# Will this change to a Trainium2 kernel pass its check?

The kernel runs 3 model parts in a row (siglip, confl, internlm) on the 8 cores of one Trainium2 chip. It is written with Tile and Bass and kept as a source tree under src/, which a build step joins into one file. The check builds it, runs it in the instruction-level simulator with the race detector on, and compares the outputs with a reference. The source before the change passes.

## The change

~~~diff
--- /dev/null
+++ b/src/common/order.py
@@ -0,0 +1,7 @@
+def sems(e, stage, *names):
+    return [e.tc.alloc_semaphore(f"{stage}_{n}") for n in names]
+def aps(*tensors):
+    return [t[:] for t in tensors]
+def banks(e, *numbers):
+    return [e.A.bank[b][:] for b in numbers]
+
--- a/src/siglip/norm_in.py
+++ b/src/siglip/norm_in.py
@@ -1,25 +1,56 @@
 from concourse import mybir
+from src.common.order import aps, banks, sems
 from src.siglip.config import EPS, K
 OP, AF = mybir.AluOpType, mybir.ActivationFunctionType
 def norm_in(e):
     nc, s, A = e.nc, e.sg, e.A
-    st = s.small[:, 0:18].rearrange("p (a b) -> p a b", a=3)
-    for t in range(4):
-        mv, rstd, nmr = s.small[:, 20 + 4 * t : 22 + 4 * t], s.small[:, 22 + 4 * t : 23 + 4 * t], s.small[:, 23 + 4 * t : 24 + 4 * t]
+    dv, po, ac, pe = sems(e, "sg_in", "dv", "po", "ac", "pe")
+    def stat(t):
+        st = s.small[:, 18 * (t % 2) : 18 * (t % 2) + 18].rearrange("p (a b) -> p a b", a=3)
         for j in range(3):
-            nc.vector.bn_stats(st[:, j, :], s.xin[:, t, j * 384 : (j + 1) * 384])
-        nc.vector.bn_aggr(mv, s.small[:, 0:18])
-        nc.vector.tensor_scalar(rstd, mv[:, 1:2], EPS, None, op0=OP.add)
-        nc.gpsimd.tensor_tensor(rstd, rstd, e.c.mhalf[:, 0:1], OP.pow)
-        nc.vector.scalar_tensor_tensor(nmr, mv[:, 0:1], -1.0, rstd, op0=OP.mult, op1=OP.mult)
-        nc.scalar.activation(s.xn[:, t, :], s.xin[:, t, :], AF.Identity, bias=nmr, scale=rstd)
-    for k in range(K):
-        ps = A.bf(k % 4, 4, 128)
+            op = nc.vector.bn_stats(st[:, j, :], s.xin[:, t, j * 384 : (j + 1) * 384])
+        op.then_inc(dv, 1)
+    def col(t, n):
+        return s.small[:, 40 + 4 * t + n : 41 + 4 * t + n]
+    done = {
+        (dv, 4 * 4 + 5): aps(s.xin, s.small, s.cols, s.hT),
+        (ac, 4 + 4): aps(s.xn, s.hT, s.xin, s.small, s.cols),
+        (po, 4): aps(e.c.mhalf, s.small),
+        (pe, 5): aps(s.xn, e.c.ident_b),
+    }
+    done[(dv, 4 * 4 + 5)] += banks(e, 0, 1, 2, 3, 4)
+    done[(ac, 4 + 4)] += banks(e, 0, 1, 2, 3, 4)
+    with e.tc.tile_critical(done=done):
+        stat(0)
         for t in range(4):
-            nc.tensor.transpose(ps[:, t, :], s.xn[:, t, k * 128 : (k + 1) * 128], e.c.ident_b[:])
-        src, g, b = ps.rearrange("p t f -> p (t f)"), s.cols[:, k : k + 1], s.cols[:, 9 + k : 10 + k]
-        if k % 2:
-            nc.scalar.activation(s.hT[:, k, :], src, AF.Identity, bias=b, scale=g)
-        else:
-            nc.vector.tensor_scalar(s.hT[:, k, :], src, g, b, op0=OP.mult, op1=OP.add)
+            mv = s.small[:, 40 + 4 * t : 42 + 4 * t]
+            nc.vector.wait_ge(dv, 4 * t + 1)
+            nc.vector.bn_aggr(mv, s.small[:, 18 * (t % 2) : 18 * (t % 2) + 18]).then_inc(dv, 1)
+            nc.vector.wait_ge(dv, 4 * t + 2)
+            nc.vector.tensor_scalar(col(t, 2), col(t, 1), EPS, None, op0=OP.add).then_inc(dv, 1)
+            nc.gpsimd.wait_ge(dv, 4 * t + 3)
+            nc.gpsimd.tensor_tensor(col(t, 3), col(t, 2), e.c.mhalf[:, 0:1], OP.pow).then_inc(po, 1)
+            if t < 3:
+                st = s.small[:, 18 * ((t + 1) % 2) : 18 * ((t + 1) % 2) + 18].rearrange("p (a b) -> p a b", a=3)
+                for j in range(3):
+                    nc.vector.bn_stats(st[:, j, :], s.xin[:, t + 1, j * 384 : (j + 1) * 384])
+            nc.vector.wait_ge(po, t + 1)
+            nc.vector.scalar_tensor_tensor(col(t, 2), col(t, 0), -1.0, col(t, 3), op0=OP.mult, op1=OP.mult).then_inc(dv, 2 if t < 3 else 1)
+            nc.scalar.wait_ge(dv, 4 * t + 4)
+            nc.scalar.activation(s.xn[:, t, :], s.xin[:, t, :], AF.Identity, bias=col(t, 2), scale=col(t, 3)).then_inc(ac, 1)
+            nc.tensor.wait_ge(ac, t + 1)
+            for k in range(K):
+                ps = A.bf(k // 2, 2, 4, 128)[:, k % 2, t, :]
+                op = nc.tensor.transpose(ps, s.xn[:, t, k * 128 : (k + 1) * 128], e.c.ident_b[:])
+                if t == 3 and (k % 2 or k == K - 1):
+                    op.then_inc(pe, 1)
+        for k in range(K):
+            src = A.bf(k // 2, 2, 512)[:, k % 2, :]
+            g, b = s.cols[:, k : k + 1], s.cols[:, 9 + k : 10 + k]
+            if k % 2:
+                nc.scalar.wait_ge(pe, k // 2 + 1)
+                nc.scalar.activation(s.hT[:, k, :], src, AF.Identity, bias=b, scale=g).then_inc(ac, 1)
+            else:
+                nc.vector.wait_ge(pe, k // 2 + 1)
+                nc.vector.tensor_scalar(s.hT[:, k, :], src, g, b, op0=OP.mult, op1=OP.add).then_inc(dv, 1)
 
~~~

## Review

The diff rewrites norm_in with hand-placed semaphores inside a tile_critical and names s.small, s.xin, s.xn, s.hT, s.cols and the banks through A.bf. Where in src/ are these allocated, and what are their shapes, and who else uses bank or tile_critical?

~~~text
$ grep -rnE 'norm_in|small|\bxin\b|\.xn\b|tile_critical|\.bank\b|def bf|mhalf|\bcols\b' src
src/schedule.py:3:from src.siglip import attn as sg_attn, ffn as sg_ffn, load as sg_load, norm_in, proj as sg_proj, qkv as sg_qkv
src/schedule.py:9:    norm_in.norm_in(e)
src/internlm/attn.py:13:    new, mx, nm, total, d = (s.small[:, a : a + 2] for a in (8, 10, 12, 14, 16))
src/internlm/plan.py:4:    "cols": (CONST + 5952, [128, 16], F32),
src/internlm/plan.py:13:    "small": (ACT + 4096, [128, 128], F32),
src/internlm/load.py:5:    consts.columns(nc, e.c, e.A.bf(7, 128), s.cols, s.rows, 16)
src/internlm/qkv.py:6:    ssq = s.small[0:64, 0:2]
src/internlm/qkv.py:8:        nc.scalar.activation(s.xn[:, r, :], y1[:, 6 + r, :], AF.Square, accum_out=ssq[:, r : r + 1])
src/internlm/qkv.py:10:    nc.gpsimd.tensor_tensor(ssq, ssq, e.c.mhalf[0:64, 0:2], OP.pow)
src/internlm/qkv.py:13:        nc.vector.tensor_scalar(s.xn[:, r, :], y1[:, 6 + r, :], ssq[:, r : r + 1], None, op0=OP.mult)
src/internlm/qkv.py:17:            nc.tensor.transpose(ps[:, k, r, :], s.xn[:, r, k * 128 : (k + 1) * 128], e.c.ident_b[0:64, 0:64])
src/internlm/qkv.py:19:        g = s.cols[:, 8 * half : 8 * half + 8].unsqueeze(2).to_broadcast([128, 8, 128])
src/internlm/qkv.py:35:    nc.vector.tensor_reduce(s.small[:, 8:10], s.t1[:, 0:2, :], axis=mybir.AxisListType.X, op=OP.add)
src/common/norm.py:17:    nc.gpsimd.tensor_tensor(rs, rs, c.mhalf[:, 0:W], OP.pow)
src/common/arena.py:22:        self.bank = [nc.alloc_psum_tensor(f"bank{i}", [128, 512], F32) for i in range(8)]
src/common/arena.py:31:        return view(self.bank[b][:], shape)
src/common/arena.py:32:    def bf(self, b, *shape):
src/common/arena.py:33:        return view(self.bank[b][:].bitcast(BF), shape)
src/common/consts.py:11:    "mhalf": (CONST + 5632, [128, 80], F32),
src/common/consts.py:20:    nc.gpsimd.memset(c.mhalf[:], -0.5)
src/common/consts.py:32:def columns(nc, c, psum, cols, rows, n):
src/common/consts.py:34:    nc.vector.tensor_copy(cols[:, 0:n], psum[:, 0:n])
src/confl/attn.py:9:    attn.scores(nc, e.c, e.A, q, k, SCALE, PAD, s.P, s.PT, s.small[:, 0:8], [0, 1, 2], [3, 4])
src/confl/attn.py:10:    den = s.small[:, 16:32].rearrange("p (s h) -> p s h", s=8)
src/confl/plan.py:9:    "cols": (CONST + 2432, [128, 128], F32),
src/confl/plan.py:44:    "small": (ACT + 19904, [128, 128], F32),
src/confl/conv.py:21:    for i, cols in enumerate((slice(0, PAD), slice(PAD + W, WW))):
src/confl/conv.py:22:        nc.vector.tensor_scalar(s.u[:, :, cols], s.u[:, :, cols], e.c.edge[:, i : i + 1], None, op0=OP.mult)
src/confl/ffn.py:7:    return s.cols[:, COL[name] : COL[name] + n]
src/confl/load.py:9:    consts.columns(nc, e.c, e.A.bf(7, 128), s.cols, s.rows, 128)
src/siglip/proj.py:6:    proj.turn(e.nc, e.c, e.A, e.sg.xo[:], K, W, e.sg.cols[:, 18:27], e.sg.xb, 5)
src/siglip/proj.py:9:    proj.turn(nc, e.c, e.A, s.mixr[:].rearrange("p r f -> p (r f)"), K, W, s.cols[:, 54:63], s.mixT, 0)
src/siglip/proj.py:13:    norm.ln_columns(nc, e.c, e.A, s.x1[:], K, W, s.cols[:, 27:36], s.cols[:, 36:45], EPS, s.h, s.cen[:], s.sq[:], s.rs[:, 0:W], [4, 5])
src/siglip/proj.py:15:    nc.vector.tensor_tensor(s.xb[:], s.x1[:], s.cols[:, 45:54].unsqueeze(2).to_broadcast([128, K, W]), OP.add)
src/siglip/norm_in.py:4:def norm_in(e):
src/siglip/norm_in.py:6:    st = s.small[:, 0:18].rearrange("p (a b) -> p a b", a=3)
src/siglip/norm_in.py:8:        mv, rstd, nmr = s.small[:, 20 + 4 * t : 22 + 4 * t], s.small[:, 22 + 4 * t : 23 + 4 * t], s.small[:, 23 + 4 * t : 24 + 4 * t]
src/siglip/norm_in.py:10:            nc.vector.bn_stats(st[:, j, :], s.xin[:, t, j * 384 : (j + 1) * 384])
src/siglip/norm_in.py:11:        nc.vector.bn_aggr(mv, s.small[:, 0:18])
src/siglip/norm_in.py:13:        nc.gpsimd.tensor_tensor(rstd, rstd, e.c.mhalf[:, 0:1], OP.pow)
(52 lines in all)
~~~

The grep placed the banks at src/common/arena.py:22 and the bf view at lines 32-33, and showed no tile_critical in src before the change; it did not show siglip's own plan. What does the arena's view do with a shape smaller than the bank, and how are tiles placed?

~~~text
$ cat -n src/common/arena.py | sed -n '1,60p'
1	from concourse import mybir
2	BF, F32 = mybir.dt.bfloat16, mybir.dt.float32
3	SIZE = {BF: 2, F32: 4}
4	BASE = 16512
5	TOTAL = 212_800
6	CONST = 0
7	W_A = 6144
8	W_B = 55872
9	W_C = 72256
10	KT = 96832
11	MID = 129600
12	ACT = 160320
13	def nbytes(shape, dtype):
14	    n = SIZE[dtype]
15	    for d in shape[1:]:
16	        n *= d
17	    return n
18	class Arena:
19	    def __init__(self, nc):
20	        self.nc, self.placed = nc, {}
21	        self.slab = nc.alloc_sbuf_tensor("slab", [128, TOTAL + 32], mybir.dt.uint8)
22	        self.bank = [nc.alloc_psum_tensor(f"bank{i}", [128, 512], F32) for i in range(8)]
23	    def place(self, name, shape, dtype, offset):
24	        end = offset + nbytes(shape, dtype)
25	        assert offset % 32 == 0 and end <= TOTAL, (name, offset, end)
26	        self.placed[name] = (offset, end)
27	        return self.nc.alloc_sbuf_tensor_at(name, list(shape), dtype, offset=BASE + offset)
28	    def place_all(self, plan, prefix=""):
29	        return Placed({k: self.place(prefix + k, s, d, o) for k, (o, s, d) in plan.items()})
30	    def f32(self, b, *shape):
31	        return view(self.bank[b][:], shape)
32	    def bf(self, b, *shape):
33	        return view(self.bank[b][:].bitcast(BF), shape)
34	class Placed:
35	    def __init__(self, tensors):
36	        self.__dict__.update(tensors)
37	def view(ap, shape):
38	    n = 1
39	    for d in shape:
40	        n *= d
41	    ap = ap[:, 0:n]
42	    if len(shape) == 1:
43	        return ap
44	    names = "abcd"[: len(shape)]
45	    return ap.rearrange(f"p ({' '.join(names)}) -> p {' '.join(names)}", **dict(zip(names, shape)))
~~~

The first grep, capped at 40 of 52 lines, did not reach siglip's plan, while the diff uses s.small up to column 55, s.xin, s.xn and s.hT. Where does src/siglip place its tiles, and which lines touch them?

~~~text
$ grep -rnE 'ACT|CONST|WEIGHT|EPS|^K|xin|small|\bhT\b|\bxn\b|"cols"' src/siglip
src/siglip/proj.py:3:from src.siglip.config import EPS, K, W
src/siglip/proj.py:13:    norm.ln_columns(nc, e.c, e.A, s.x1[:], K, W, s.cols[:, 27:36], s.cols[:, 36:45], EPS, s.h, s.cen[:], s.sq[:], s.rs[:, 0:W], [4, 5])
src/siglip/config.py:3:EPS, SCALE = 1e-6, 0.11785113
src/siglip/norm_in.py:2:from src.siglip.config import EPS, K
src/siglip/norm_in.py:6:    st = s.small[:, 0:18].rearrange("p (a b) -> p a b", a=3)
src/siglip/norm_in.py:8:        mv, rstd, nmr = s.small[:, 20 + 4 * t : 22 + 4 * t], s.small[:, 22 + 4 * t : 23 + 4 * t], s.small[:, 23 + 4 * t : 24 + 4 * t]
src/siglip/norm_in.py:10:            nc.vector.bn_stats(st[:, j, :], s.xin[:, t, j * 384 : (j + 1) * 384])
src/siglip/norm_in.py:11:        nc.vector.bn_aggr(mv, s.small[:, 0:18])
src/siglip/norm_in.py:12:        nc.vector.tensor_scalar(rstd, mv[:, 1:2], EPS, None, op0=OP.add)
src/siglip/norm_in.py:15:        nc.scalar.activation(s.xn[:, t, :], s.xin[:, t, :], AF.Identity, bias=nmr, scale=rstd)
src/siglip/norm_in.py:19:            nc.tensor.transpose(ps[:, t, :], s.xn[:, t, k * 128 : (k + 1) * 128], e.c.ident_b[:])
src/siglip/norm_in.py:22:            nc.scalar.activation(s.hT[:, k, :], src, AF.Identity, bias=b, scale=g)
src/siglip/norm_in.py:24:            nc.vector.tensor_scalar(s.hT[:, k, :], src, g, b, op0=OP.mult, op1=OP.add)
src/siglip/attn.py:7:    attn.scores(e.nc, e.c, e.A, q, k, SCALE, 0, s.P, s.PT, s.small[:, 40:48], [0, 1, 2], [3, 4])
src/siglip/attn.py:8:    den = s.small[:, 64:80].rearrange("p (s h) -> p s h", s=8)
src/siglip/plan.py:1:from src.common.arena import ACT, BF, CONST, F32, MID, W_A
src/siglip/plan.py:5:    "cols": (CONST + 1824, [128, 72], F32),
src/siglip/plan.py:6:    "rs": (CONST + 2112, [128, 80], F32),
src/siglip/plan.py:11:    "xin": (ACT, [128, 4, 1152], BF),
src/siglip/plan.py:12:    "xn": (ACT + 9216, [128, 4, 1152], BF),
src/siglip/plan.py:13:    "hT": (ACT + 18432, [128, K, 512], BF),
src/siglip/plan.py:14:    "qk": (ACT + 27648, [128, 4, 512], BF),
src/siglip/plan.py:15:    "v": (ACT + 31744, [128, 4, 2, 73], BF),
src/siglip/plan.py:16:    "P": (ACT + 32928, [128, 2, 512], BF),
src/siglip/plan.py:17:    "PT": (ACT + 34976, [128, 2, 4, 512], BF),
src/siglip/plan.py:18:    "small": (ACT + 43168, [128, 128], F32),
src/siglip/plan.py:19:    "mixs": (ACT + 44416, [64, 8, 144], BF),
src/siglip/plan.py:20:    "mixr": (ACT + 46720, [64, 8, 144], BF),
src/siglip/plan.py:21:    "xo": (ACT + 49024, [64, 1152], BF),
src/siglip/plan.py:22:    "mixT": (ACT + 51328, [128, K, W], BF),
src/siglip/plan.py:23:    "x1": (ACT, [128, K, W], F32),
src/siglip/plan.py:24:    "xb": (ACT + 2304, [128, K, W], F32),
src/siglip/plan.py:25:    "cen": (ACT + 4608, [128, K, W], F32),
src/siglip/plan.py:26:    "sq": (ACT + 6912, [128, K, W], BF),
src/siglip/plan.py:27:    "h": (ACT + 8064, [128, K, W], BF),
src/siglip/plan.py:28:    "hall": (ACT + 9216, [128, 8, K * W], BF),
src/siglip/plan.py:29:    "hid": (ACT + 18432, [128, 5, 512], BF),
src/siglip/plan.py:30:    "send0": (ACT + 27648, [128, 8, 192], BF),
src/siglip/plan.py:31:    "send1": (ACT + 30720, [128, 8, 192], BF),
src/siglip/plan.py:32:    "send2": (ACT + 33792, [128, 8, 192], BF),
(48 lines in all)
~~~

The first grep showed tile_critical nowhere in the unchanged src, yet the change depends on its done argument, mapping semaphore and count to access patterns. Where in the library are tile_critical and its done argument defined?

~~~text
$ grep -rnE 'tile_critical|\bdone\b' lib/concourse
(library or docs, not printed)
~~~

The arena lines show banks of 512 F32, so bf(b, 2, 4, 128) takes all 1024 BF columns; view cuts nothing wrongly. Plan lines give small 128 columns. The library search pointed to tile_rust.pyi:849. What must done contain, and what does tile_critical wait for at entry and exit?

~~~text
$ cat -n lib/concourse/tile_rust.pyi | sed -n '845,915p'
(library or docs, not printed)
~~~

The stub gives the signature of tile_critical with done as a map from semaphore and count to access patterns, but no entry or exit semantics. What do the docs say of tile_critical, its done argument, entry waits, and a same-engine read after write?

~~~text
$ grep -rnE 'tile_critical|done=|wait_critical_data_deps|same engine|own engine|bn_stats' docs
(library or docs, not printed)
~~~

The docs search pointed to docs/trainium-docs/programming-models/02-tile.md lines 118 to 160, which say that the body is raw even within one engine. Does done cover memory by tensor or by address, and what does a tensor's listed count have to include?

~~~text
$ cat -n docs/trainium-docs/programming-models/02-tile.md | sed -n '114,180p'
(library or docs, not printed)
~~~

02-tile.md lines 147-171 showed that the body has to add exactly the largest value listed for a semaphore: dv gives 1 + 4*2 + 3*2 + 1 + 5 = 21, as listed. Line 163 refuses listed memory that is not a tile if it overlaps a pool or a tensor that is no alias of it, and arena.py:21 has slab beneath the placements. How does alloc_sbuf_tensor_at treat an enclosing tensor?

~~~text
$ grep -rnE 'alloc_sbuf_tensor_at|not its alias|shares bytes' lib/concourse
(library or docs, not printed)
~~~

A second open question: lines 118 and 169 leave order in one engine to the body, and the bn_stats writes are covered by a later instruction's increment. Do the docs say that an engine's instructions finish in order?

~~~text
$ grep -rnE 'in order|in-order|out of order|race detector|alloc_sbuf_tensor_at|overlapping allocation' docs/trainium-docs
(library or docs, not printed)
~~~

02-tile.md line 323 advises placing aliases inside an SBUF tensor that is not used otherwise and stays open for the whole context, so slab is likely no obstacle. 02-psum.md line 206 guards PSUM by bank: in the change DVE (k=0) and Activation (k=1) read bank 0 after one pe count, unordered. Are two reads of one bank a conflict too?

~~~text
$ cat -n docs/trainium-docs/memories/02-psum.md | sed -n '176,225p'
(library or docs, not printed)
~~~

02-psum.md lines 187-206 answered that two reads do collide: Vector and Scalar reading one bank and quadrant without an order is an error, whatever the bytes, and the race detector enforces it. By 02-tile.md line 118, Tile adds no wait between the body's instructions. Does the check report this conflict on banks 0 to 3?

## Verdict

1. The change replaces Tile's ordering in norm_in with a tile_critical body and semaphores dv, ac, po, pe, and packs two k blocks into each of PSUM banks 0 to 3 (bank k // 2; bank 4 holds k = 8 alone).
2. Before, neighbouring k used different banks (k % 4), and Tile serialised accesses per bank (02-psum.md:206). Now Tile adds no waits between the body's instructions (02-tile.md:118).
3. Counts: dv is 1 + 4*2 + 3*2 + 1 + 5 = 21, ac is 4 + 4 = 8, po 4, pe 5; each equals the listed value. The diff has one engine incrementing each semaphore.
4. Statistics: columns 0-17 and 18-35 of small alternate, and the doubled increment on scalar_tensor_tensor comes behind the bn_stats in a strict FIFO queue (02-psum.md:210). Columns end at 56 of 128 (plan.py:18).
5. Edges: done lists xin, xn, small, cols, hT, mhalf, ident_b and banks 0-4; Tile orders the entry and exit (02-tile.md:153). The slab under the placements (arena.py:21) is likely unused otherwise, as 02-tile.md:323 asks of a tensor that encloses aliases.
6. Decisive: arena.py:22 gives a bank 512 F32, so k=0 and k=1 lie in bank 0. Vector's tensor_scalar (k=0) and Scalar's activation (k=1) both follow a body wait for pe >= 1, and the body has no wait between them. The same holds for banks 1, 2, 3. All 128 partitions are read, so quadrants coincide. 02-psum.md:187 and 206 make unordered reads by two engines a PsumBankConflict even on different bytes. The hazard should fire.

Forecast: data race.

## The check

~~~text
tile_stack_siglip_confl_internlm.py: 34 modules, 927 lines
E   concourse.bass_interp.WorkerRaceCondition: Worker process crashed during simulation: 1 (exit code 1), 2 (exit code 1), 3 (exit code 1), 4 (exit code 1), 5 (exit code 1), 6 (exit code 1), 7 (exit code 1), 8 (exit code 1)
E   Worker 1 raised bass_rust.PsumBankConflict: PSUM bank conflict (core 0): Activation READ(bank0) and the earlier DVE READ(bank0) both use PSUM bank 0, partitions 0-31, and nothing orders them: the earlier instruction is DVE instruction #30 and engine Activation is only synchronized with DVE instructions through #29. Two engines may not access one 2048-byte PSUM bank within the same 32-partition quadrant at the same time, reads included and whether or not their bytes overlap (here partitions 0-127 on DVE and 0-127 on Activation): the bank is one single-ported RAM per partition and the hardware does not arbitrate. On trn2 the NEFF runs to completion and NRT reports TRAINIUM_NC_ERROR_TYPE_PSUM_COLLISION (NRT_EXEC_COMPLETED_WITH_ERR, code 1004), a colliding read can return corrupted data and a colliding Activation or DVE write is mostly dropped; measured for every pairing of a PE write, an Activation read or write and a DVE read or write in one block, clean across quadrants and across banks. Order the two with a semaphore wait, or put them on different banks. (neuron-cc's scheduler fe
E   Prior Instruction I-362 : DVE TensorScalarPtr wait:S[DVE_88]>=5 out=[dt.bfloat16@timed_kernel/sg_hT_110_set:[[4608, 128], [1, 512]]] in=[dt.bfloat16@bank0_set:[[1024, 128], [1, 512]], dt.float32@timed_kernel/sg_cols_102_set:[[72, 128], [1, 1]], dt.float32@timed_kernel/sg_cols_102_set+9:[[72, 128], [1, 1]]] op0=AluOpType.mult reverse0=False op1=AluOpType.add reverse1=False apply_transpose=False is_tensor_scalar_addr=False is_scalar_tensor_tensor=False is_tensor_tensor_scan=False negate_second_output=False  update:S[sg_in_dv]++1 layer=timed_kernel
E   Current Instruction I-364 : ACT Activation wait:S[DVE_88]>=5 out=[dt.bfloat16@timed_kernel/sg_hT_110_set+512:[[4608, 128], [1, 512]]] in=[dt.bfloat16@bank0_set+512:[[1024, 128], [1, 512]], dt.float32@timed_kernel/sg_cols_102_set+10:[[72, 128], [1, 1]], dt.float32@timed_kernel/sg_cols_102_set+1:[[72, 128], [1, 1]], 0] func=ActivationFunctionType.Identity  update:S[sg_in_ac]++1 layer=timed_kernel
E   Prior READ AP: PhysicalAccessPattern(ap=[[1024, 128], [1, 512]], offset=0, dtype=dt.bfloat16, dynamic_ap_info=None, memref='bank0', memsetref='bank0_set', shape_register=None, bass_ap=None)
E   Current READ AP: PhysicalAccessPattern(ap=[[1024, 128], [1, 512]], offset=512, dtype=dt.bfloat16, dynamic_ap_info=None, memref='bank0', memsetref='bank0_set', shape_register=None, bass_ap=None)
E   Prior Instruction Traceback:
E     File "test_sim_stack_siglip_confl_internlm.py", line 1161, in test_tile_stack_siglip_confl_internlm
E       _rtest()
E     File "test_sim_stack_siglip_confl_internlm.py", line 867, in test_tile_stack_siglip_confl_internlm
E       _ret = tile_stack_siglip_confl_internlm_kernel(tc, ins, outs)
E     File "src/main.py:28, in tile_stack_siglip_confl_internlm_kernel
E       schedule__run(e)
E     File "src/schedule.py:9, in schedule__run
E       siglip_norm_in__norm_in(e)
E     File "src/siglip/norm_in.py:55, in siglip_norm_in__norm_in
E       nc.vector.tensor_scalar(s.hT[:, k, :], src, g, b, op0=siglip_norm_in__OP.mult, op1=siglip_norm_in__OP.add).then_inc(dv, 1)
E   Current Instruction Traceback:
E     File "test_sim_stack_siglip_confl_internlm.py", line 1161, in test_tile_stack_siglip_confl_internlm
E       _rtest()
E     File "test_sim_stack_siglip_confl_internlm.py", line 867, in test_tile_stack_siglip_confl_internlm
E       _ret = tile_stack_siglip_confl_internlm_kernel(tc, ins, outs)
E     File "src/main.py:28, in tile_stack_siglip_confl_internlm_kernel
E       schedule__run(e)
E     File "src/schedule.py:9, in schedule__run
E       siglip_norm_in__norm_in(e)
E     File "src/siglip/norm_in.py:52, in siglip_norm_in__norm_in
E       nc.scalar.activation(s.hT[:, k, :], src, siglip_norm_in__AF.Identity, bias=b, scale=g).then_inc(ac, 1)
E   (The other workers' errors are in this exception's `raised`, and on stderr.)
1 failed
~~~

## Finding the cause

The check reported the conflict on bank 0 between DVE I-362 and Activation I-364, as traced, from src/siglip/norm_in.py lines 55 and 52. Choosing the engine by k // 2 instead of k gives each bank one reading engine. Does that clear the conflict, with the listed counts unchanged?

The message is a PsumBankConflict on core 0: Activation I-364 (norm_in.py:52, k=1, BF offset 512) reads bank0 while the earlier DVE I-362 (norm_in.py:55, k=0, offset 0) also reads bank0, and nothing orders them. For even k below 8 the change places blocks k and k + 1 in one bank through A.bf(k // 2, 2, 512), but still picks the engine by k % 2, so the two halves of banks 0 to 3 go to different engines. At these reads the body has both engines wait for pe >= k // 2 + 1, which orders them behind the transposes and not with each other; the S[DVE_88]>=5 that both printed instructions carry does not order them with each other either. The previous code put neighbouring k in different banks (k % 4) and had Tile's ordering; between the instructions of the critical body Tile adds no waits. Two k in one bank, read by different engines with no wait between them, set it off.

~~~diff
--- a/src/siglip/norm_in.py
+++ b/src/siglip/norm_in.py
@@ -47,7 +47,7 @@
         for k in range(K):
             src = A.bf(k // 2, 2, 512)[:, k % 2, :]
             g, b = s.cols[:, k : k + 1], s.cols[:, 9 + k : 10 + k]
-            if k % 2:
+            if k // 2 % 2:
                 nc.scalar.wait_ge(pe, k // 2 + 1)
                 nc.scalar.activation(s.hT[:, k, :], src, AF.Identity, bias=b, scale=g).then_inc(ac, 1)
             else:
~~~

The check likely passes. DVE takes k = 0, 1, 4, 5, 8 (five dv increments) and Activation takes k = 2, 3, 6, 7 (four ac increments), so 21 and 8 in done stay true, and each bank is read by one engine after its pe count.

~~~text
tile_stack_siglip_confl_internlm.py: 34 modules, 927 lines
Relative error of output 0 in the simulator: 3.580e-03
Relative error of output 1 in the simulator: 4.733e-03
Relative error of output 2 in the simulator: 6.135e-03
1 passed
~~~

## Why

In src/siglip/norm_in.py the change puts k=0 and k=1 into PSUM bank 0 but picks the engine by k % 2. DVE reads k=0 and Activation reads k=1; the body has both wait for pe >= 1, and nothing orders the two reads. The check raised PsumBankConflict on bank0, DVE I-362 (line 55) against Activation I-364 (line 52), at different offsets. Picking the engine by k // 2 % 2, the one line changed, made the check pass. The runs do not separate the packing from the move into the body.

In these runs of norm_in, two engines reading halves of one bank with nothing ordering them failed, while the source before the change (bank k % 4, engine k % 2) and the version that passed, each with one reading engine per bank, held.

Read before the verdict: src/common/arena.py:1-60, lib/concourse/tile_rust.pyi:845-915, docs/trainium-docs/programming-models/02-tile.md:114-180, docs/trainium-docs/memories/02-psum.md:176-225.
